# Will this change to a Trainium2 kernel pass its check?

The kernel runs 3 model parts in a row (gemma, jetmoe, whisper) on the 8 cores of one Trainium2 chip. It is written with Tile and Bass and kept as a source tree under src/, which a build step joins into one file. The check builds it, runs it in the instruction-level simulator with the race detector on, and compares the outputs with a reference. The source before the change passes.

## The change

~~~diff
--- a/src/schedule.py
+++ b/src/schedule.py
@@ -18,10 +18,12 @@
 from src.whisper.config import D as D_WHISPER
 from src.whisper.loads import load_first, load_third, second_loads
 from src.whisper.order import (
-    background, before_x, first_norm, first_residual, first_swap, mix, mlp_half as whisper_mlp, queries, scores, second_residual,
+    background, before_x, first_norm, first_residual, mix, mlp_half as whisper_mlp, queries, scores, second_residual,
     self_attention, spread_vectors,
 )
-from src.whisper.plan import open_exchange, place_first, place_late, place_middle, place_small, place_x
+from src.whisper.plan import (
+    open_exchange, open_first_exchange, place_first, place_late, place_middle, place_small, place_x,
+)
 def early_pieces(j, end, after=None):
     first = len(j.ring.slots)
     add_slots(j, end)
@@ -98,6 +100,7 @@
         hand_on(j, i)
     last_products(j, second_loads(w))
     place_small(w)
+    open_first_exchange(w)
     first_norm(w, banks)
     last_rows(j)
     load_third(w)
@@ -106,7 +109,6 @@
     collect_first(j)
     background(w)
 def whisper(j, w):
-    first_swap(w)
     self_attention(w, lambda: last_sums(j))
     end(j)
     place_late(w)
--- a/src/whisper/order.py
+++ b/src/whisper/order.py
@@ -38,13 +38,12 @@
     project_qkv(k, 1)
     out()
     evacuate_qk(k)
+    swap_c(k)
     project_qkv(k, 2)
     evacuate_v(k)
-def first_swap(k):
-    swap_c(k)
-    k.bg.run("T00 T01")
 def self_attention(k, meanwhile):
     run = k.bg.run
+    run("T00 T01")
     self_transposes(k)
     self_scores(k, 0)
     self_scores(k, 1)
@@ -56,28 +55,30 @@
     k.warm(1, 0)
     self_mix_o(k)
     gather_mix_o(k)
+    run("T20")
     self_transposes_c(k)
     self_scores(k, 2)
-    meanwhile()
+    run("T21")
     self_softmax(k, 2)
-    run("k_bias K00 K01 T20")
+    run("T30")
     self_mix_transpose(k, (2,))
     k.warm(1, 4)
     self_mix_c(k)
     gather_mix_c(k)
+    meanwhile()
     row_tables(k)
     clear_middle_head(k)
-    run("K10 K11 T21")
+    run("k_bias K00 K01 K10 K11 T31")
     k.stream.behind(k.middle[0], k.last)
 def first_residual(k):
     run = k.bg.run
     run("M0 own K20")
     k.res1 = residual(k, "residual", k.xb, 4, 0, "res1")
-    o_projection(k, lambda: run("K21 T30"), lambda: run("T31"))
+    o_projection(k, lambda: run("K21"), lambda: run("K30"))
     k.stream.behind(k.middle[1], k.sums_sent)
 def queries(k):
     bg = k.bg
-    bg.run("norms K30")
+    bg.run("norms")
     bg.run("T40 K31")
     fold_cq(k)
     bg.loads += k.late
@@ -134,6 +135,7 @@
     mlp(k)
     down(k)
     exchange_partials(k)
+    k.ex_first.settle()
     k.ex.settle()
     k.warm(6, 5)
     reduce_columns(k)
--- a/src/whisper/plan.py
+++ b/src/whisper/plan.py
@@ -62,6 +62,9 @@
     k.sel = m.tile("small", "sel", [120, 2, P])
     k.tok = m.tile("small", "tok", [120, 2, T])
     k.tokC = m.tile("small", "tokC", [120, TC])
+    k.qkc_in = m.tile("small", "qkc_in", [T, 2, 32])
+def open_first_exchange(k):
+    k.ex_first = k.net.open([k.qkc_in], sends=1, lanes=1)
 def place_late(k):
     m = k.map
     k.PT = m.tile("late1", "PT", [P, 12, 240])
@@ -89,7 +92,6 @@
     k.kcr = m.tile("kv", "kcr", [P, HF])
     k.vr = m.tile("kv", "vr", [P, NF, 192])
     k.vo = m.tile("kv", "vo", [P, NF, P])
-    k.qkc_in = m.tile("land", "qkc_in", [T, 2, 32])
     k.cqc = m.tile("land", "cqc", [T, 64])
     k.MO = m.tile("land", "MO", [P, N_CORES, T])
     k.MC = m.tile("land", "MC", [P, 2, T])
@@ -99,6 +101,6 @@
     k.ST1, k.ST2 = (m.tile("land", n, [T, N_CORES, 2], F32) for n in ("ST1", "ST2"))
     k.Y3 = m.tile("land", "Y3", [P, NK * T])
     k.OUT = m.tile("land", "OUT", [T, N_CORES, CW])
-    k.landing = [k.qkc_in, k.cqc, k.MO, k.MC, k.X1, k.kx, k.kcr, k.vr, k.vo, k.CO, k.CM, k.X2, k.ST1, k.ST2, k.Y3]
-    k.ex = k.net.open([*k.landing, k.OUT], sends=19, lanes=1, ledger=True)
+    k.landing = [k.cqc, k.MO, k.MC, k.X1, k.kx, k.kcr, k.vr, k.vo, k.CO, k.CM, k.X2, k.ST1, k.ST2, k.Y3]
+    k.ex = k.net.open([*k.landing, k.OUT], sends=18, lanes=1, ledger=True)
 
--- a/src/whisper/self_attn.py
+++ b/src/whisper/self_attn.py
@@ -58,5 +58,5 @@
     def moves(par):
         at = (128, 0)[par]
         return [(1, [(k.qkc_in[:, n, :], k.qk[:, n, at : at + 32])]) for n in range(2)]
-    k.ex.swap(moves).wait()
+    k.ex_first.swap(moves).wait()
 
~~~

## Review

The diff moves the tile qkc_in from the map region land to small, gives it its own exchange ex_first, and reorders runs of background pieces such as T20, T30 and K30. Where do src lines define or use ex_first-like exchanges, swap, settle, net.open, and the regions small and land?

~~~text
$ grep -rnE 'net\.open|\.settle\(|\.swap\(|"small"|"land"|qkc_in|def open|def swap|def settle|sends=' src
src/jetmoe/order.py:116:def settle(k):
src/jetmoe/order.py:117:    k.ex.settle()
src/jetmoe/plan.py:66:def open_exchange(k, *hand_over):
src/jetmoe/plan.py:68:    k.ex = k.net.open(landing, sends=3 + 2 * len(BATCHES) + len(hand_over) * 2, lanes=7)
src/whisper/cross_attn.py:107:def swap_cq(k):
src/whisper/cross_kv.py:77:def swap_k(k, lo, hi):
src/whisper/cross_kv.py:84:    k.ex.swap(moves).wait()
src/whisper/cross_kv.py:85:def swap_v(k, lo, hi):
src/whisper/cross_kv.py:92:    k.ex.swap(moves).wait()
src/whisper/order.py:93:    bg.settle()
src/whisper/order.py:99:    k.bg.settle()
src/whisper/order.py:103:    k.bg.settle()
src/whisper/order.py:137:    k.ex.settle()
src/whisper/plan.py:54:    k.hT = m.tile("small", "hT", [P, NK, T])
src/whisper/plan.py:55:    k.sP = m.tile("small", "sP", [T, 3, T])
src/whisper/plan.py:56:    k.qkT = m.tile("small", "qkT", [P, 2, T])
src/whisper/plan.py:57:    k.qkcT = m.tile("small", "qkcT", [64, 2, T])
src/whisper/plan.py:58:    k.sPT = [m.tile("small", f"sPT{n}", [T, 2 - n, T]) for n in range(2)]
src/whisper/plan.py:59:    k.mixO = m.tile("small", "mixO", [P, T])
src/whisper/plan.py:60:    k.mixC = m.tile("small", "mixC", [32, T])
src/whisper/plan.py:61:    k.s_mx, k.s_nm, k.s_sum, k.s_rl = (m.tile("small", "s_" + n, [T, 3], F32) for n in ("mx", "nm", "sum", "rl"))
src/whisper/plan.py:62:    k.sel = m.tile("small", "sel", [120, 2, P])
src/whisper/plan.py:63:    k.tok = m.tile("small", "tok", [120, 2, T])
src/whisper/plan.py:64:    k.tokC = m.tile("small", "tokC", [120, TC])
src/whisper/plan.py:86:def open_exchange(k):
src/whisper/plan.py:92:    k.qkc_in = m.tile("land", "qkc_in", [T, 2, 32])
src/whisper/plan.py:93:    k.cqc = m.tile("land", "cqc", [T, 64])
src/whisper/plan.py:94:    k.MO = m.tile("land", "MO", [P, N_CORES, T])
src/whisper/plan.py:95:    k.MC = m.tile("land", "MC", [P, 2, T])
src/whisper/plan.py:96:    k.X1, k.X2 = (m.tile("land", n, [P, NK, T]) for n in ("X1", "X2"))
src/whisper/plan.py:97:    k.CO = m.tile("land", "CO", [P, N_CORES, T])
src/whisper/plan.py:98:    k.CM = m.tile("land", "CM", [64, N_CORES, TC])
src/whisper/plan.py:99:    k.ST1, k.ST2 = (m.tile("land", n, [T, N_CORES, 2], F32) for n in ("ST1", "ST2"))
src/whisper/plan.py:100:    k.Y3 = m.tile("land", "Y3", [P, NK * T])
src/whisper/plan.py:101:    k.OUT = m.tile("land", "OUT", [T, N_CORES, CW])
src/whisper/plan.py:102:    k.landing = [k.qkc_in, k.cqc, k.MO, k.MC, k.X1, k.kx, k.kcr, k.vr, k.vo, k.CO, k.CM, k.X2, k.ST1, k.ST2, k.Y3]
src/whisper/plan.py:103:    k.ex = k.net.open([*k.landing, k.OUT], sends=19, lanes=1, ledger=True)
src/whisper/self_attn.py:22:        moves = [(ptc[0:32, n, :], k.qk[:, n, bass.ds(k.c_at, 32)]), (ptc[32:64, n, :], k.qkc_in[:, n, :])]
src/whisper/self_attn.py:57:def swap_c(k):
src/whisper/self_attn.py:60:        return [(1, [(k.qkc_in[:, n, :], k.qk[:, n, at : at + 32])]) for n in range(2)]
(58 lines in all)
~~~

The list placed qkc_in at src/whisper/plan.py:92 in land, and small at lines 54 to 64; net.open and swap themselves were not defined in those lines. From the diff's hunks in src/whisper/plan.py: which regions and tiles stand around small and kv?

~~~text
$ cat -n src/whisper/plan.py | sed -n '1,80p'
1	from src.common.arena import Space
2	from src.common.types import F32, N_CORES, P
3	from src.whisper.config import CW, D, HF, NF, NK, NM, T, TC, UP
4	def place_x(k):
5	    k.x_landing = k.map.tile("x", "x", [P, D])
6	    k.x = k.x_landing[0:T, :]
7	def place_first(k):
8	    m: Space = k.map
9	    k.w_qkv = [m.tile("load1", "w_" + n, [P, NK, CW]) for n in "qkv"]
10	    k.w_ck = [m.tile("load1", f"w_ck{n}", [P, 5, 320]) for n in range(2)]
11	    k.b_qkv = m.tile("load1", "b_qkv", [1, 3, CW])
12	    k.b_ck = m.tile("load1", "b_ck", [1, 320])
13	    k.rowsO = m.tile("load1", "rowsO", [3, CW])
14	    k.b_cq = m.tile("load1", "b_cq", [1, CW])
15	    k.mem = [m.tile("load2", f"mem{f}", [P, D]) for f in range(4)]
16	    k.b_cv = m.tile("load2", "b_cv", [1, 320])
17	    k.w_oO = m.tile("load3", "w_oO", [P, N_CORES, CW])
18	    k.w_oC = m.tile("load3", "w_oC", [P, 2, CW])
19	    k.rowsA = m.tile("load3", "rowsA", [2, D])
20	    k.rowsB = m.tile("load3", "rowsB", [4, D])
21	    k.b_qkvb = m.tile("keep", "b_qkvb", [T, 3, CW])
22	    k.lnA = m.tile("keep", "lnA", [P, NK, 2], F32)
23	    k.lnB = m.tile("keep", "lnB", [P, NK, 4])
24	    k.mask = m.tile("keep", "mask", [T, T])
25	    k.second = m.tile("keep", "second", [1, 2])
26	    k.eps = m.tile("keep", "eps", [P, 1], F32)
27	    k.QA, k.QB, k.QC = (m.tile("keep", n, [P, 120]) for n in ("QA", "QB", "QC"))
28	    k.every16 = m.tile("keep", "every16", [P, 16])
29	    k.b_ckf = m.tile("keep", "b_ckf", [P, 3], F32)
30	    k.b_cvb = m.tile("keep", "b_cvb", [P, 320])
31	    k.own = m.tile("keep", "own", [80, 2, 7], F32)
32	    k.xb = m.tile("keep", "xb", [80, 2, T], F32)
33	    k.upGB = m.tile("keep", "upGB", [P, NM, 2], F32)
34	    k.xn = m.tile("temp", "xn", [T, D])
35	    k.qk = m.tile("temp", "qk", [T, 2, CW])
36	    k.v = m.tile("temp", "v", [T, CW])
37	def place_middle(k):
38	    m = k.map
39	    k.mem += [m.tile("w_mid", f"mem{f}", [P, D]) for f in (4, 5)]
40	    k.w_cq = m.tile("w_mid", "w_cq", [P, NK, CW])
41	    k.w_cv = [m.tile("w_mid", f"w_cv{n}", [P, 5, 320]) for n in range(2)]
42	    k.w_coO = m.tile("w_mid", "w_coO", [P, N_CORES, CW])
43	    k.w_up = m.tile("w_up", "w_up", [P, NK, UP])
44	    k.w_coC = m.tile("w_up", "w_coC", [64, 4, CW])
45	    k.b_up = m.tile("w_up", "b_up", [1, UP])
46	    k.w_down = m.tile("w_down", "w_down", [P, NM, D])
47	    k.P = [m.tile(region, f"P{j}", [120, 2 * HF]) for j, region in enumerate(("w_up", "w_down"))]
48	    k.memT = m.tile("memT", "memT", [P, NK, HF])
49	    k.kn = m.tile("kv", "kn", [P, 2 * HF])
50	    k.vn = m.tile("kv", "vn", [P, NF, 320])
51	    k.kco = m.tile("kv", "kco", [P, HF])
52	def place_small(k):
53	    m = k.map
54	    k.hT = m.tile("small", "hT", [P, NK, T])
55	    k.sP = m.tile("small", "sP", [T, 3, T])
56	    k.qkT = m.tile("small", "qkT", [P, 2, T])
57	    k.qkcT = m.tile("small", "qkcT", [64, 2, T])
58	    k.sPT = [m.tile("small", f"sPT{n}", [T, 2 - n, T]) for n in range(2)]
59	    k.mixO = m.tile("small", "mixO", [P, T])
60	    k.mixC = m.tile("small", "mixC", [32, T])
61	    k.s_mx, k.s_nm, k.s_sum, k.s_rl = (m.tile("small", "s_" + n, [T, 3], F32) for n in ("mx", "nm", "sum", "rl"))
62	    k.sel = m.tile("small", "sel", [120, 2, P])
63	    k.tok = m.tile("small", "tok", [120, 2, T])
64	    k.tokC = m.tile("small", "tokC", [120, TC])
65	def place_late(k):
66	    m = k.map
67	    k.PT = m.tile("late1", "PT", [P, 12, 240])
68	    k.cq_rows = m.tile("late1", "cq_rows", [2, 2, CW])
69	    k.row_of = m.tile("late1", "row_of", [2, 2, T])
70	    k.cq_gb = m.tile("late1", "cq_gb", [T, 2, CW], F32)
71	    k.cq = m.tile("late1", "cq", [T, CW])
72	    k.c_mx, k.c_nm, k.c_rl = (m.tile("late1", n, [120, 2], F32) for n in ("c_mx", "c_nm", "c_rl"))
73	    k.c_sum = m.tile("late1", "c_sum", [120, 3], F32)
74	    k.c_R = m.tile("late1", "c_R", [120, 2, T])
75	    k.c_RC = m.tile("late1", "c_RC", [120, TC])
76	    k.norm = m.tile("late1", "norm", [P, T + TC], F32)
77	    k.cmixO = m.tile("late1", "cmixO", [P, T])
78	    k.cmixC = m.tile("late1", "cmixC", [64, TC])
79	    k.res3 = m.tile("late1", "res3", [T, CW], F32)
80	    k.spread3 = m.tile("late2", "spread3", [P, 2, T], F32)
~~~

The printed lines of the first grep hold none of src/schedule.py, so the order of stages outside the diff's hunks is still unseen. From the diff's hunks in src/schedule.py: which stage runs before open_first_exchange, where does open_exchange run, and what stands between first_norm and self_attention?

~~~text
$ cat -n src/schedule.py | sed -n '60,139p'
60	    place_last_bank(j)
61	    turn_half(j, 1, 1)
62	    shared_tile(j, 0)
63	    gather(j, 2)
64	    turn_half(j, 2, 0)
65	    shared_tile(j, 1)
66	    turn_half(j, 2, 1)
67	    end_gemma(g)
68	def jetmoe(g, j, w):
69	    store_gemma(g, range(NT - 1))
70	    look_back(g.nc, [g.out_all[NT - 1]])
71	    add_slots(j, RING)
72	    load_ring(j, EARLY, RING)
73	    store_gemma(g, [NT - 1])
74	    last_tiles(j)
75	    g.map.free("rows")
76	    j.map.free("hidden")
77	    fall_back(j)
78	    j.map.free("keep", "temp")
79	    place_x(w)
80	    gate_projection(j, w.x_landing)
81	    load_ring(j, RING, None)
82	    up_projection(j)
83	def jetmoe_to_whisper(j, w):
84	    def hand_on(k, i):
85	        cols = batch_columns(i)
86	        n = min(cols.stop, D_WHISPER) - cols.start
87	        if n > 0:
88	            to_everyone(k.ex, w.x_landing, slice(cols.start, cols.start + n), k.near[i][0:OWN:TB, 0, 0:n])
89	    rows(j)
90	    place_first(w)
91	    load_first(w)
92	    w.warm = Warm(w, j.warm.zeros)
93	    before_x(w)
94	    banks = [j.bank[b] for b in j.map.banks("turned")[1]]
95	    spread_vectors(w, banks)
96	    for i in range(LAST):
97	        sum_batch(j, i)
98	        hand_on(j, i)
99	    last_products(j, second_loads(w))
100	    place_small(w)
101	    first_norm(w, banks)
102	    last_rows(j)
103	    load_third(w)
104	    place_middle(w)
105	    open_exchange(w)
106	    collect_first(j)
107	    background(w)
108	def whisper(j, w):
109	    first_swap(w)
110	    self_attention(w, lambda: last_sums(j))
111	    end(j)
112	    place_late(w)
113	    first_residual(w)
114	    store(j, 0)
115	    queries(w)
116	    settle(j)
117	    scores(w)
118	    store(j, 1)
119	    store(j, 2)
120	    mix(w)
121	    second_residual(w)
122	    whisper_mlp(w)
123	def run_program(g, j, w):
124	    gemma(g, j)
125	    gemma_to_jetmoe(g, j)
126	    jetmoe(g, j, w)
127	    jetmoe_to_whisper(j, w)
128	    whisper(j, w)
~~~

The first grep pointed at bg.settle in src/whisper/order.py:93 to 103 and k.ex.settle at line 137. From the diff's hunks in src/whisper/order.py: in what order do the background pieces T20, T21, T30, T31, K00 to K31 run against the stages that use them?

~~~text
$ cat -n src/whisper/order.py | sed -n '1,80p'
1	from src.common.order import Background, look_back
2	from src.common.spread import feature_columns
3	from src.whisper.columns import co_projection, o_projection, residual
4	from src.whisper.config import CW, NK, T
5	from src.whisper.cross_attn import (
6	    cross_mix, cross_norm, cross_out, cross_q, cross_q_tiles, cross_qc_tile, cross_scores, cross_softmax,
7	    cross_spread, cross_transpose, fold_cq, spread_cq, swap_cq,
8	)
9	from src.whisper.cross_kv import kv_units, reads, swap_k, swap_v
10	from src.whisper.layer_norm import ln1_normalize, ln1_transpose
11	from src.whisper.loads import late_loads, middle_loads
12	from src.whisper.mlp import (
13	    down, exchange_partials, final_residual, fold_up, fold_up_columns, gather_output, mlp, reduce_columns, store,
14	)
15	from src.whisper.prologue import clear_middle_head, constants, core_registers, qkv_bias, residual_columns, row_tables
16	from src.whisper.self_attn import (
17	    evacuate_qk, evacuate_v, gather_mix_c, gather_mix_o, project_qkv, self_mix_c, self_mix_o, self_mix_transpose,
18	    self_scores, self_softmax, self_transposes, self_transposes_c, swap_c,
19	)
20	def before_x(k):
21	    k.nc.scalar.preload_act_table_set("natural_log_exp_and_others")
22	    constants(k)
23	    core_registers(k)
24	def spread_vectors(k, banks):
25	    a, b = (bank[:] for bank in banks)
26	    feature_columns(k, k.rowsA, k.lnA, a[:, 0 : 2 * NK].rearrange("p (a n) -> p a n", n=2))()
27	    qkv_bias(k, b[0:T, 0 : 3 * CW].rearrange("t (n c) -> t n c", n=3))
28	def background(k):
29	    k.bg = Background(k, kv_units(k), reads)
30	    k.late = late_loads(k)
31	    k.middle = middle_loads(k)
32	def first_norm(k, banks):
33	    k.warm(6, 0)
34	    ln1_normalize(k)
35	    ln1_transpose(k, banks)
36	    out = residual_columns(k)
37	    project_qkv(k, 0)
38	    project_qkv(k, 1)
39	    out()
40	    evacuate_qk(k)
41	    project_qkv(k, 2)
42	    evacuate_v(k)
43	def first_swap(k):
44	    swap_c(k)
45	    k.bg.run("T00 T01")
46	def self_attention(k, meanwhile):
47	    run = k.bg.run
48	    self_transposes(k)
49	    self_scores(k, 0)
50	    self_scores(k, 1)
51	    run("T10 T11")
52	    k.warm(2, 0)
53	    self_softmax(k, 0)
54	    self_softmax(k, 1)
55	    self_mix_transpose(k, (0, 1))
56	    k.warm(1, 0)
57	    self_mix_o(k)
58	    gather_mix_o(k)
59	    self_transposes_c(k)
60	    self_scores(k, 2)
61	    meanwhile()
62	    self_softmax(k, 2)
63	    run("k_bias K00 K01 T20")
64	    self_mix_transpose(k, (2,))
65	    k.warm(1, 4)
66	    self_mix_c(k)
67	    gather_mix_c(k)
68	    row_tables(k)
69	    clear_middle_head(k)
70	    run("K10 K11 T21")
71	    k.stream.behind(k.middle[0], k.last)
72	def first_residual(k):
73	    run = k.bg.run
74	    run("M0 own K20")
75	    k.res1 = residual(k, "residual", k.xb, 4, 0, "res1")
76	    o_projection(k, lambda: run("K21 T30"), lambda: run("T31"))
77	    k.stream.behind(k.middle[1], k.sums_sent)
78	def queries(k):
79	    bg = k.bg
80	    bg.run("norms K30")
~~~

The stage order is now known: in src/schedule.py place_small stands at line 100, open_exchange at 105, and meanwhile is last_sums at 110; pieces come from kv_units in src/whisper/cross_kv.py and Background in src/common/order.py. Where are last_sums, end and kv_units defined?

~~~text
$ grep -rnE 'def last_sums|def end\(|class |def kv_units|def reads|def tile\(|def free\(|def open|def swap|def settle|def wait|small|def last_rows|def collect_first|Network|Exchange|\.ledger|lanes' src
src/jetmoe/order.py:104:def last_rows(k):
src/jetmoe/order.py:108:def collect_first(k):
src/jetmoe/order.py:111:def last_sums(k):
src/jetmoe/order.py:114:def end(k):
src/jetmoe/order.py:116:def settle(k):
src/jetmoe/plan.py:66:def open_exchange(k, *hand_over):
src/jetmoe/plan.py:68:    k.ex = k.net.open(landing, sends=3 + 2 * len(BATCHES) + len(hand_over) * 2, lanes=7)
src/jetmoe/routed.py:9:class Pipeline:
src/jetmoe/routed.py:25:class Projection:
src/whisper/cross_attn.py:107:def swap_cq(k):
src/whisper/cross_kv.py:60:def reads(name, pending):
src/whisper/cross_kv.py:62:def kv_units(k):
src/whisper/cross_kv.py:77:def swap_k(k, lo, hi):
src/whisper/cross_kv.py:85:def swap_v(k, lo, hi):
src/whisper/plan.py:52:def place_small(k):
src/whisper/plan.py:54:    k.hT = m.tile("small", "hT", [P, NK, T])
src/whisper/plan.py:55:    k.sP = m.tile("small", "sP", [T, 3, T])
src/whisper/plan.py:56:    k.qkT = m.tile("small", "qkT", [P, 2, T])
src/whisper/plan.py:57:    k.qkcT = m.tile("small", "qkcT", [64, 2, T])
src/whisper/plan.py:58:    k.sPT = [m.tile("small", f"sPT{n}", [T, 2 - n, T]) for n in range(2)]
src/whisper/plan.py:59:    k.mixO = m.tile("small", "mixO", [P, T])
src/whisper/plan.py:60:    k.mixC = m.tile("small", "mixC", [32, T])
src/whisper/plan.py:61:    k.s_mx, k.s_nm, k.s_sum, k.s_rl = (m.tile("small", "s_" + n, [T, 3], F32) for n in ("mx", "nm", "sum", "rl"))
src/whisper/plan.py:62:    k.sel = m.tile("small", "sel", [120, 2, P])
src/whisper/plan.py:63:    k.tok = m.tile("small", "tok", [120, 2, T])
src/whisper/plan.py:64:    k.tokC = m.tile("small", "tokC", [120, TC])
src/whisper/plan.py:86:def open_exchange(k):
src/whisper/plan.py:103:    k.ex = k.net.open([*k.landing, k.OUT], sends=19, lanes=1, ledger=True)
src/whisper/self_attn.py:57:def swap_c(k):
src/schedule.py:24:from src.whisper.plan import open_exchange, place_first, place_late, place_middle, place_small, place_x
src/schedule.py:100:    place_small(w)
src/gemma/order_mlp.py:36:    k.ex_hid = k.net.open(k.hid.values(), sends=12, lanes=5)
src/gemma/order_mlp.py:84:def end(k):
src/gemma/plan.py:63:def open_early(k):
src/gemma/plan.py:65:    k.ex = k.net.open(landing, sends=24, lanes=6)
src/gemma/plan.py:77:    k.ex_out = k.net.open([k.rows["z"], *k.out_all], sends=8, lanes=8)
src/gemma/loads.py:24:    small = [(k.g2_raw[:, i], as_row(ins[name])) for i, name in enumerate(("g_a2", "g_m2"))]
src/gemma/loads.py:25:    small.append((k.gm_raw[:], by_partition(ins["g_m"][0:256])))
src/gemma/loads.py:26:    small.append((k.gr_raw[:], ins["g_m"][256:288].rearrange("(i j) -> i j", j=2)))
src/gemma/loads.py:30:    loads += [Load([k.g2_raw, k.gm_raw, k.gr_raw], small), wq, wo]
(87 lines in all)
~~~

The printed imports in src/whisper/order.py:1 point at Background in src/common/order.py, and the diff moves the pieces T00, T01, T20 to T31, k_bias, K00, K01 and K30 between its run sites. How does run order and settle the pieces, and what bound does it put on pieces in flight?

~~~text
$ cat -n src/common/order.py | sed -n '1,75p'
1	from concourse import mybir
2	from src.common.types import P
3	def run(steps, count=None):
4	    while count is None or count > 0:
5	        try:
6	            next(steps)
7	        except StopIteration:
8	            return
9	        if count is not None:
10	            count -= 1
11	def start_after(tc, what, earlier, reason="keep bulk loads out of the exchange's way"):
12	    data = mybir.DependencyInfo(mybir.DependencyClass.Sync, mybir.DependencyReason.DATA)
13	    tc.add_manual_dep(what, earlier.ins.name, data, reason=reason)
14	def ignore(tc, later, earlier, reason):
15	    for one in earlier:
16	        tc.declare_no_dep(later.ins, one.ins, reason=reason)
17	def look_back(nc, tiles):
18	    nc.sync.keepalive_nop([nc.sync.lower_ap(tile[:]) for tile in tiles])
19	WIDTH = 512
20	def make_zeros(k, region):
21	    zeros = k.map.tile(region, "zeros", [P, WIDTH])
22	    k.nc.vector.memset(zeros[:], 0.0)
23	    return zeros
24	class Warm:
25	    def __init__(self, k, zeros, place=None):
26	        self.k, self.zeros = k, zeros
27	        self.place = place or (lambda bank: k.map.bank(bank, [P, WIDTH]))
28	    def __call__(self, count, bank):
29	        out, zeros = self.place(bank), self.zeros
30	        for _ in range(count):
31	            self.k.nc.tensor.matmul(out[:], zeros[:, 0:P], zeros[:], start=True, stop=True)
32	class Background:
33	    def __init__(self, k, units, needs):
34	        self.k, self.units, self.needs = k, units, needs
35	        self.evacuate, self.pending = None, ""
36	        self.loads = []
37	    def run(self, names, load=True):
38	        for name in names.split():
39	            assert not self.pending or not self.needs(name, self.pending), (name, self.pending)
40	            after = self.units.pop(name)()
41	            self.settle()
42	            self.evacuate, self.pending = after, name
43	            if self.loads and load:
44	                self.k.stream.behind([self.loads.pop(0)], self.k.last)
45	    def settle(self):
46	        if self.evacuate:
47	            self.evacuate()
48	        self.evacuate, self.pending = None, ""
~~~

The printed imports in src/whisper/order.py:9 point at kv_units in src/whisper/cross_kv.py for pieces T20 to T31 and K00 to K31, and the grep showed swaps at lines 84 and 92. Which banks and which tiles do those pieces use, and what do K pieces require before them?

~~~text
$ cat -n src/whisper/cross_kv.py | sed -n '1,80p'
1	from itertools import count
2	from src.common.matmul import accumulate, affine, copy, turn
3	from src.common.types import ACT, ALU, BF16, DVE, P, ts
4	from src.whisper.config import HF, NF, NK
5	from src.whisper.prologue import vector_units
6	def transpose(k, f, half):
7	    def unit():
8	        pt = k.map.bank("memT", [P, 5, P], BF16, turn=half)
9	        k.last = turn(k.nc, k.const.ident, [(pt[:, a, :], k.mem[f][:, 5 * half + a :: NK]) for a in range(5)])
10	        dst = k.memT[:, 5 * half : 5 * half + 5, ts(f, P)]
11	        return lambda: copy(k.nc, (DVE, ACT)[half], dst, pt[:])
12	    return unit
13	def k_heads(k, f, n, bank):
14	    cell = {}
15	    dst, bias = k.kn[:, HF * n + 128 * f : HF * n + 128 * f + 128], k.b_ckf[:, n : n + 1]
16	    cols = slice(192 * n, 192 * n + 128)
17	    def multiply(half):
18	        pairs = [(k.w_ck[half][:, a, cols], k.memT[:, 5 * half + a, ts(f, P)]) for a in range(5)]
19	        k.last = accumulate(k.nc, cell["ps"][:], pairs, first=half == 0, last=half == 1)
20	    def first():
21	        cell["ps"] = bank([P, P])
22	        multiply(0)
23	    def second():
24	        multiply(1)
25	        ps = cell["ps"]
26	        if n == 0:
27	            return lambda: k.nc.vector.tensor_scalar(out=dst, in0=ps[:], scalar1=bias, scalar2=None, op0=ALU.add)
28	        return lambda: affine(k.nc, ACT, dst, ps[:], 1.0, bias)
29	    def whole():
30	        first()
31	        return second()
32	    return first, second, whole
33	def k_middle(k, f, bank):
34	    def unit():
35	        ps = bank([P, P])
36	        for a in range(NK):
37	            for b in range(2):
38	                k.nc.tensor.matmul(
39	                    ps[64 * b : 64 * b + 64, :], lhsT=k.w_ck[a // 5][:, a % 5, 128:192],
40	                    rhs=k.memT[:, a, ts(f + b, P)], start=a == 0, stop=a == NK - 1,
41	                )
42	        def out():
43	            for b in range(2):
44	                half = slice(64 * b, 64 * b + 64)
45	                affine(k.nc, ACT, k.kco[0:64, ts(f + b, P)], ps[half, :], 1.0, k.b_ckf[half, 2:3])
46	        return out
47	    return unit
48	def v_frames(k, f, bank):
49	    cell = {}
50	    def pairs(half):
51	        return [(k.memT[:, 5 * half + a, ts(f, P)], k.w_cv[half][:, a, :]) for a in range(5)]
52	    def first():
53	        cell["ps"] = bank([P, 320])
54	        k.last = accumulate(k.nc, cell["ps"][:], pairs(0), last=False)
55	    def second():
56	        ps = cell["ps"]
57	        k.last = accumulate(k.nc, ps[:], pairs(1), first=False)
58	        return lambda: k.nc.vector.tensor_tensor(out=k.vn[:, f, :], in0=ps[:], in1=k.b_cvb[:], op=ALU.add)
59	    return first, second
60	def reads(name, pending):
61	    return pending[0] == "T" and name[0] != "T" and pending[1] == name[1]
62	def kv_units(k):
63	    k.kv_banks, turns = "kv", count()
64	    def bank(shape):
65	        return k.map.bank(k.kv_banks, shape, turn=next(turns))
66	    units = vector_units(k, bank)
67	    for f in range(NF):
68	        v = v_frames(k, f, bank)
69	        for n in range(2):
70	            units[f"T{f}{n}"] = transpose(k, f, n)
71	            for part, unit in zip(("a", "b", ""), k_heads(k, f, n, bank)):
72	                units[f"K{f}{n}{part}"] = unit
73	            units[f"V{f}{n}"] = v[n]
74	        if f % 2 == 0:
75	            units[f"M{f}"] = k_middle(k, f, bank)
76	    return units
77	def swap_k(k, lo, hi):
78	    at = slice(128 * lo, 128 * hi)
79	    def moves(par):
80	        other = (1 - par) * HF
~~~

The lines of src/whisper/cross_kv.py:8 showed transpose pieces taking the bank memT by turn and lines 64-65 the bank kv; Background checks pending pieces at line 39. Which lines of src set the banks memT, kv and scores?

~~~text
$ grep -rnE 'memT"|"kv"|memT=|kv=|land=|small=|def bank|def banks|class Space|class Net|class Map|Space\(|\.net = |import.*[Nn]et|\.bank\(|kv_banks|\.place\(' src
src/jetmoe/route.py:41:    k.route_ps = k.map.bank("route", [P, 512])
src/jetmoe/plan.py:46:    k.bank = [None, *(m.bank("all", [P, 512], turn=i) for i in range(1, N_BANKS))]
src/jetmoe/plan.py:48:    k.bank[0] = k.map.bank("all", [P, 512])
src/whisper/cross_attn.py:11:    rows = k.map.bank("cq_rows", [2, CW])
src/whisper/cross_attn.py:20:    ps = k.map.bank("cq_gb", [T, 2, CW])
src/whisper/cross_attn.py:26:    ps = k.map.bank("cq", [T, CW])
src/whisper/cross_attn.py:33:    pt = k.map.bank("cqT", [P, T], BF16)
src/whisper/cross_attn.py:40:    ptc = k.map.bank("cqcT", [64, TC])
src/whisper/cross_attn.py:44:    s = k.map.bank("cross_scores", [120, 3, 512], turn=j)
src/whisper/cross_attn.py:63:    pp = k.map.bank("cross_pT", [P, 6, 120], BF16, turn=2 * j + g)
src/whisper/cross_attn.py:82:    so = k.map.bank("norm", [P, T + TC])
src/whisper/cross_attn.py:89:        k.oT = k.map.bank("cross_mix", [P, T])
src/whisper/cross_attn.py:90:        k.oC = k.map.bank("cross_mix", [64, TC], turn=1)
src/whisper/cross_kv.py:8:        pt = k.map.bank("memT", [P, 5, P], BF16, turn=half)
src/whisper/cross_kv.py:63:    k.kv_banks, turns = "kv", count()
src/whisper/cross_kv.py:64:    def bank(shape):
src/whisper/cross_kv.py:65:        return k.map.bank(k.kv_banks, shape, turn=next(turns))
src/whisper/prologue.py:48:    pt = k.map.bank("x_own", [80, 2, T], BF16)
src/whisper/mlp.py:13:        ps = k.map.bank("up_rows", [2, cols.stop - cols.start], turn=n)
src/whisper/mlp.py:18:    ps = k.map.bank("upgb", [P, NM, 2])
src/whisper/mlp.py:24:    ups = [k.map.bank("up", [P, T], turn=m) for m in range(NM)]
src/whisper/mlp.py:62:    dn = [k.map.bank("down", [P, hi - lo, T], turn=b) for b, (lo, hi) in enumerate(PARTS)]
src/whisper/mlp.py:87:    pt = k.map.bank("x2T", [T, 2, 80])
src/whisper/mlp.py:94:    ps = k.map.bank("reduce", [T, CW])
src/whisper/order.py:95:    k.kv_banks = "kv_last"
src/whisper/plan.py:48:    k.memT = m.tile("memT", "memT", [P, NK, HF])
src/whisper/plan.py:49:    k.kn = m.tile("kv", "kn", [P, 2 * HF])
src/whisper/plan.py:50:    k.vn = m.tile("kv", "vn", [P, NF, 320])
src/whisper/plan.py:51:    k.kco = m.tile("kv", "kco", [P, HF])
src/whisper/plan.py:88:    k.kx = m.tile("kv", "kx", [P, HF])
src/whisper/plan.py:89:    k.kcr = m.tile("kv", "kcr", [P, HF])
src/whisper/plan.py:90:    k.vr = m.tile("kv", "vr", [P, NF, 192])
src/whisper/plan.py:91:    k.vo = m.tile("kv", "vo", [P, NF, P])
src/whisper/columns.py:24:    yps = [k.map.bank("columns", [80, T], turn=m) for m in range(2)]
src/whisper/self_attn.py:9:        k.qk_ps = k.map.bank("qk", [T, 2, CW])
src/whisper/self_attn.py:10:        k.v_ps = k.map.bank("v", [T, CW])
src/whisper/self_attn.py:20:    ptc = k.map.bank("qkcT", [64, 2, T], BF16)
src/whisper/self_attn.py:28:    k.s_ps.append(k.map.bank("self_scores", [T, T], turn=h))
src/whisper/self_attn.py:44:    mo = k.map.bank("self_mix", [P, 2, T])
src/whisper/self_attn.py:50:    mc = k.map.bank("self_mix", [32, T])
(73 lines in all)
~~~

That list did not show where bank names are assigned to PSUM banks; it did show memT, self_scores, columns, cq_rows and kv as names passed to map.bank. Which lines under src/common assign these banks and the SBUF regions small, land, late1, kv and memT, and who shares them?

~~~text
$ grep -rnE 'memT|self_scores|small|late1|land\b|kv_last|cq_rows|columns|self_mix|qkcT|shared|turned|def |w_mid|load2|\bkv\b' src/common/plan.py
4:def _stack(base, sizes):
10:def _end(spans, name):
34:def _slots(*places):
39:    "shared": (_GEMMA["work"][0], 16896),
59:def _on(name, offset, size):
64:    "load2": _on("hs_all", 0, 11264),
65:    "load3": _on("shared", 8192, 8704),
68:    "w_mid": _on("slot5", 0, 18432),
71:    "memT": _on("slot9", 0, 16384),
72:    "kv": _on("routed", 0, 16384),
73:    "land": _on("slot0", 0, 16384),
74:    "small": _on("slot2", 0, 8192),
76:    "late1": _on("rows", 0, 12288),
112:        "x_turned": (6, 0),
113:        "shared": (0, 0, 6, 0),
114:        "shared_turned": (6, 7),
115:        "shared_rows": (6, 7),
119:        "turned": ((6, 7), (6, 7), (6, 7), (6, 7)),
127:        "qkcT": 7,
128:        "self_scores": (6, 5, 7),
130:        "self_mix": 5,
131:        "memT": (0, 1),
132:        "kv": (2, 3, 4),
133:        "kv_last": (6, 7),
134:        "columns": (5, 6),
136:        "cq_rows": 0,
~~~

The table put memT on banks 0 and 1 and slot9, kv on 2 to 4, columns on 5 and 6, cq_rows on 0, small on slot2. Hazards: bank 4 warmed before meanwhile, slot2 reused by qkc_in, exchange counts, a pending piece's bank. From last_sums in src/jetmoe/order.py:111: which PSUM banks or tiles does it still read?

~~~text
$ cat -n src/jetmoe/order.py | sed -n '62,126p'
62	    k.hs.append(shared_activate(k, b))
63	def last_tiles(k):
64	    last = TB - 1
65	    k.tc.mark_branch_hint_location("dense", "LikelyTaken", engines=FETCHING)
66	    norm_scale(k, last - 1)
67	    gather(k, last)
68	    for h in range(2):
69	        turn_half(k, last, h)
70	    norm_scale(k, last)
71	    slot_scales_prepare(k, 0, last)
72	    slot_scales_prepare(k, last, TB)
73	    shared_tile(k, last - 1, scaled=True)
74	    slot_scales(k)
75	    evacuate_gathered(k, (ND - 1, *range(0, 4)))
76	    shared_products(k, last)
77	    evacuate_gathered(k, range(4, BLOCKS_BEFORE))
78	    for b in range(last):
79	        shared_turn(k, b, k.hs[b])
80	    keep_own_rows(k)
81	def fall_back(k):
82	    with k.tc.If(k.overflows > 0, label="dense"):
83	        dense(k)
84	def gate_projection(k, *hand_over):
85	    place_experts(k)
86	    k.p = Pipeline(k)
87	    open_exchange(k, *hand_over)
88	    gate_section(k, k.p)
89	def up_projection(k):
90	    arrivals = shared_gather(k)
91	    place_routed(k)
92	    up_section(k, k.p)
93	    for arrival in arrivals:
94	        arrival.wait()
95	    place_send(k)
96	def rows(k):
97	    down_section(k, k.p)
98	    k.map.free("sg", "hs_all")
99	    shared_rows_exchange(k)
100	    k.arrivals = [send_rows(k, i) for i in range(LAST)]
101	def last_products(k, beside):
102	    last_products_section(k, k.p, beside)
103	    k.map.free(*(f"slot{i}" for i in range(RING)))
104	def last_rows(k):
105	    last_windows_section(k, k.p)
106	    k.map.free("routed")
107	    k.arrivals.append(send_rows(k, LAST))
108	def collect_first(k):
109	    for i in range(LAST):
110	        collect(k, i)
111	def last_sums(k):
112	    sum_batch(k, LAST)
113	    collect(k, LAST)
114	def end(k):
115	    k.map.free("rows", "early", "arrive")
116	def settle(k):
117	    k.ex.settle()
118	    k.ex.settle_root()
~~~

Those lines show last_sums as sum_batch and collect, and the ring slots freed at line 103 before place_small, but not which banks sum_batch touches. From sum_batch, k.near and net.open with sends, lanes and ledger: which lines compute the last sums, and where are open, swap, settle and the counts defined?

~~~text
$ grep -rnE 'def sum_batch|\.near\b|ledger|lanes\b|def (open|swap|settle|settle_root|warm)\(|sends\b|\.swap\(|self\.(sends|sent|due|left)\b|sums_sent|k\.arrive|"sums?"|alloc_semaphore|"self_(mix_)?(pT|T)"|"self_pT' src
src/jetmoe/config.py:35:CUT_BANKS, TURN_BANKS, SUM_BANKS = (BANKS["jetmoe"][name] for name in ("cut", "turned", "sums"))
src/jetmoe/route.py:62:    sums = tile("route", "sums", [P, 2], F32)
src/jetmoe/order.py:116:def settle(k):
src/jetmoe/plan.py:53:    k.near, k.far = [], []
src/jetmoe/plan.py:56:        k.near.append(m.tile("near", f"near{i}", [P, in_sbuf // 2, n]))
src/jetmoe/plan.py:57:        k.far.append([k.nc.dram_tensor(f"far{i}", [rows, n], k.near[i].dtype)] if rows else [])
src/jetmoe/plan.py:67:    landing = [k.hs_all, k.sx[0:OWN, :], *k.y_recv, *k.near, *(far for fars in k.far for far in fars), *hand_over]
src/jetmoe/plan.py:68:    k.ex = k.net.open(landing, sends=3 + 2 * len(BATCHES) + len(hand_over) * 2, lanes=7)
src/jetmoe/combine.py:50:        copy(k.nc, DVE if name == "vector" else ACT, k.near[in_batch(g)[0]][0:OWN, 0, cols], ob)
src/jetmoe/combine.py:51:def sum_batch(k, i):
src/jetmoe/combine.py:59:    near, far = k.near[i], k.far[i]
src/jetmoe/combine.py:69:    near = [(out[b, 0:n, :].rearrange("(a q) f -> q a f", q=2 * QOWN), k.near[i][b:P:TB, :, :]) for b in range(TB)]
src/whisper/cross_kv.py:84:    k.ex.swap(moves).wait()
src/whisper/cross_kv.py:92:    k.ex.swap(moves).wait()
src/whisper/order.py:77:    k.stream.behind(k.middle[1], k.sums_sent)
src/whisper/order.py:130:    k.stream.behind(k.bg.loads, k.sums_sent)
src/whisper/plan.py:61:    k.s_mx, k.s_nm, k.s_sum, k.s_rl = (m.tile("small", "s_" + n, [T, 3], F32) for n in ("mx", "nm", "sum", "rl"))
src/whisper/plan.py:103:    k.ex = k.net.open([*k.landing, k.OUT], sends=19, lanes=1, ledger=True)
src/whisper/columns.py:40:    k.sums_sent = k.ex.last_send
src/whisper/self_attn.py:42:    turn_out(k, "self_pT", DVE, k.sPT[len(heads) == 1][:], [k.sP[:, h, :] for h in heads])
src/whisper/self_attn.py:61:    k.ex.swap(moves).wait()
src/schedule.py:88:            to_everyone(k.ex, w.x_landing, slice(cols.start, cols.start + n), k.near[i][0:OWN:TB, 0, 0:n])
src/gemma/order_mlp.py:36:    k.ex_hid = k.net.open(k.hid.values(), sends=12, lanes=5)
src/gemma/plan.py:65:    k.ex = k.net.open(landing, sends=24, lanes=6)
src/gemma/plan.py:77:    k.ex_out = k.net.open([k.rows["z"], *k.out_all], sends=8, lanes=8)
src/common/order.py:45:    def settle(self):
src/common/plan.py:120:        "sums": ({"vector": 0, "scalar": 1}, {"vector": 2, "scalar": 3}, {"vector": 2}, {"scalar": 3}),
src/common/plan.py:129:        "self_pT": 6,
src/common/ring.py:47:        self.left, self.pieces = [per_piece] * count, []
src/common/ring.py:55:        self.left[i] -= 1
src/common/ring.py:56:        return [] if self.left[i] else [self.ring.freed]
src/common/exchange.py:26:    def open(self, outs, sends, lanes, ledger=False):
src/common/exchange.py:27:        block = Block(self, f"stream{self.opened % self.STREAMS}", outs, sends, lanes, ledger, first=not self.opened)
src/common/exchange.py:33:    def __init__(self, net, stream, outs, sends, lanes, ledger, first):
src/common/exchange.py:34:        self.net, self.nc, self.ledger = net, net.nc, ledger
src/common/exchange.py:35:        n = RING if first else sends + lanes
src/common/exchange.py:40:        slots = list(self.cc.sems)[n - sends - lanes :]
src/common/exchange.py:41:        self.arrivals, self.lanes = slots[:sends], slots[sends:]
src/common/exchange.py:52:        if self.ledger:
src/common/exchange.py:53:            return self.lanes[0]
(49 lines in all)
~~~

The sums banks at src/common/plan.py:120 are 0 to 3, so warm on bank 4 misses them. src/common/exchange.py:27 numbers the stream by self.opened modulo STREAMS, and ex_first adds one opening while the jetmoe exchange is unsettled. What is STREAMS, and what do open, swap and wait do with a stream's counts and slots?

~~~text
$ cat -n src/common/exchange.py | sed -n '1,80p'
1	import concourse.bass as bass
2	from concourse.kernels.custom_comms import collective
3	from src.common.topology import Topology
4	from src.common.types import ALL, ALU, POOL, as_ap
5	RING = 42
6	EVERY_PAIR = 16
7	def _dims(n):
8	    return " ".join("abcd"[:n])
9	def slots(n):
10	    return dict(repeat=f"R p {_dims(n)} -> S p R {_dims(n)}")
11	def stacked(n):
12	    return dict(repeat=f"R p {_dims(n)} -> S (R p) {_dims(n)}")
13	def dealt(n):
14	    return dict(rearrange=f"R (S p) {_dims(n)} -> S (R p) {_dims(n)}")
15	class Arrival:
16	    def __init__(self, block, slot, count, landing):
17	        self.block, self.slot, self.count, self.landing = block, slot, count, landing
18	    def wait(self):
19	        self.block.cc.wait_inc(self.slot, self.count, acquire=self.landing)
20	class Exchange:
21	    STREAMS = 4
22	    def __init__(self, tc):
23	        self.tc, self.nc = tc, tc.nc
24	        self.topology = Topology(tc)
25	        self.opened = 0
26	    def open(self, outs, sends, lanes, ledger=False):
27	        block = Block(self, f"stream{self.opened % self.STREAMS}", outs, sends, lanes, ledger, first=not self.opened)
28	        self.opened += 1
29	        return block
30	    def sum_to_owners(self, parts, mine):
31	        collective(self.tc, "ReduceScatter", ALU.add, ALL, ins=[parts], outs=[mine])
32	class Block:
33	    def __init__(self, net, stream, outs, sends, lanes, ledger, first):
34	        self.net, self.nc, self.ledger = net, net.nc, ledger
35	        n = RING if first else sends + lanes
36	        self.block = net.tc.collective(
37	            replica_groups=ALL, shared_outs=[as_ap(o) for o in outs], sems=n, stream=stream
38	        )
39	        self.cc = self.block.__enter__()
40	        slots = list(self.cc.sems)[n - sends - lanes :]
41	        self.arrivals, self.lanes = slots[:sends], slots[sends:]
42	        self.unread = []
43	        self.unread_by_root = []
44	    @property
45	    def last_send(self):
46	        return self.cc.last_trigger
47	    def _sent(self):
48	        if self.block is not None:
49	            self.block.__exit__(None, None, None)
50	            self.block = None
51	    def _lane(self):
52	        if self.ledger:
53	            return self.lanes[0]
54	        lane = self.lanes.pop(0)
55	        self.lanes.append(lane)
56	        while any(u[0] is lane for u in self.unread):
57	            self._settle_oldest()
58	        return lane
59	    def everyone(self, dst, src, tracked=False, **pattern):
60	        slot, how = self.arrivals.pop(0), {}
61	        if not tracked:
62	            lane = how["local_sem"] = self._lane()
63	            self.unread.append((lane, self.nc.gpsimd.remote_dma_broadcast_local_sem_inc, [src]))
64	        count = self.cc.remote_dma_broadcast_einops(dst, src, remote_sem=slot, **how, **pattern)
65	        self._sent()
66	        return Arrival(self, slot, count, [dst])
67	    def both(self, piece):
68	        return self.swap(lambda parity: [(flip, [piece(parity)]) for flip in (1, 0)])
69	    def swap(self, moves):
70	        slot, lane, topology = self.arrivals.pop(0), self._lane(), self.net.topology
71	        for arm, rank in topology.arms(POOL):
72	            chosen, transfers = moves(rank % 2), []
73	            for n, (flip, pieces) in enumerate(chosen):
74	                peer = topology.peer(arm, rank ^ flip).pa
75	                to = [([src], [bass.Dst(dst, rid=peer.rid, pnc=peer.pnc, write_sem=slot.sem)]) for dst, src in pieces]
76	                mask = topology.share(arm, rank ^ flip, n, len(chosen))
77	                copy = dict(pieces=to, alu_op=bass.HOSTGEN_ALU_COPY)
78	                transfers.append(bass.RemoteDMATransfer(dma_engine_mask=mask, **copy))
79	            self.cc.remote_dma_fused(transfers, local_sem=lane)
80	        every = [piece for parity in range(2) for _, pieces in moves(parity) for piece in pieces]
~~~

STREAMS is 4 at src/common/exchange.py:21, and a non-ledger swap takes its own slot and lane at line 70, so two slots suffice for ex_first; wait_inc names the slot. What settle and the library do with a stream's counts was not printed.

## Verdict

1. The change gives qkc_in its own exchange, opened before w.ex, sends it before project_qkv(2), runs T20 to T31 earlier and last_sums later.
2. Memory: qkc_in was in land on slot0 and is now in small on slot2. src/jetmoe/order.py:103 frees the ring slots inside last_products, before place_small. The size 8192 likely holds it; T and TC were not read.
3. Exchange: ex_first has one slot and one lane (src/common/exchange.py:40-41, 70), the swap waits on that slot, and w.ex drops from 19 sends to 18. STREAMS is 4, so one more opening likely leaves w.ex off the unsettled jetmoe exchange's stream. The library's semaphore limits and settle were not read, so this stays open and weighs most.
4. Bank turns: memT is on banks 0 and 1. Background.run settles the previous piece after each new unit, and T11, T20, T21, T30, T31 alternate, so no piece takes the bank of a pending one. K31 settles T40 before fold_cq, whose cq_rows is bank 0.
5. The assertion in Background.run (src/common/order.py:39), which calls reads: T30 is pending before k_bias and T31 before M0, and reads matches neither pair; K30 comes after T31 is settled.
6. last_sums: the sums table gives banks 0 to 3 and ends on bank 3. Before it come warm on bank 4 and T pieces on banks 0 and 1, which T00 to T11 already used. The kv pieces stay after it.
7. The pieces keep their guards, so the kernel likely passes.

Forecast: passes.

## The check

~~~text
tile_stack_gemma_jetmoe_whisper_b.py: 50 modules, 3283 lines
Relative error of output 0 in the simulator: 7.878e-03
Relative error of output 1 in the simulator: 8.922e-03
Relative error of output 2 in the simulator: 1.004e-02
1 passed
~~~

## What the pass rests on

The check printed 1 passed with three relative errors and no race. The printed table gives memT banks 0 and 1 and cq_rows bank 0, and K31 follows T40 just before fold_cq in the diff. What stands in queries after that run, and which later call evacuates the pending piece?

~~~text
$ cat -n src/whisper/order.py | sed -n '70,110p'
70	    clear_middle_head(k)
71	    run("k_bias K00 K01 K10 K11 T31")
72	    k.stream.behind(k.middle[0], k.last)
73	def first_residual(k):
74	    run = k.bg.run
75	    run("M0 own K20")
76	    k.res1 = residual(k, "residual", k.xb, 4, 0, "res1")
77	    o_projection(k, lambda: run("K21"), lambda: run("K30"))
78	    k.stream.behind(k.middle[1], k.sums_sent)
79	def queries(k):
80	    bg = k.bg
81	    bg.run("norms")
82	    bg.run("T40 K31")
83	    fold_cq(k)
84	    bg.loads += k.late
85	    bg.run("T41 M2")
86	    spread_cq(k)
87	    bg.run("K40")
88	    swap_k(k, 0, 4)
89	    bg.run("T50 T51 K41")
90	    cross_q(k)
91	    bg.run("K50 K51 M4 v_bias", load=False)
92	    swap_cq(k)
93	    cross_q_tiles(k)
94	    bg.settle()
95	    swap_k(k, 4, 6)
96	    k.kv_banks = "kv_last"
97	    k.res2 = residual(k, "residual2", k.x1f, 5, 2, "res2", more=6)
98	def value(k, f, load=True):
99	    k.bg.run("V%d0 V%d1" % (f, f), load=load)
100	    k.bg.settle()
101	    swap_v(k, f, f + 1)
102	def scores(k):
103	    k.bg.run("V00 V01 V10 V11")
104	    k.bg.settle()
105	    swap_v(k, 0, 2)
106	    cross_scores(k, 0)
107	    cross_qc_tile(k)
108	    cross_softmax(k, 0)
109	    value(k, 2)
110	    cross_scores(k, 1)
~~~

Those lines show fold_cq at line 83 directly after T40 K31, and T41 M2 at line 85; Background.settle runs only with a following piece or a settle call such as line 94. From the bank name cq_rows at src/whisper/cross_attn.py:11: what does fold_cq write into bank 0, and which engine evacuates it?

~~~text
$ cat -n src/whisper/cross_attn.py | sed -n '1,42p'
1	import concourse.bass as bass
2	from src.common.exchange import slots
3	from src.common.matmul import accumulate, copy, product, scaled_sum, turn
4	from src.common.norms import exponentials, negative_max
5	from src.common.spread import split
6	from src.common.types import ACT, ALU, BF16, DVE, F32, P
7	from src.whisper.config import CW, HF, NA, NB, NK, SCALE, T, TC
8	from src.whisper.layer_norm import token_stats
9	def fold_cq(k):
10	    nc = k.nc
11	    rows = k.map.bank("cq_rows", [2, CW])
12	    pairs = [(k.lnB[:, a, 0:2], k.w_cq[:, a, :]) for a in range(NK)]
13	    k.last = accumulate(nc, rows[:], pairs + [(k.second[:], k.b_cq[:])])
14	    full = k.map.tile("late1", "cq_full", [2, CW], F32)
15	    copy(nc, DVE, full[:], rows[:])
16	    split(nc, k.cq_rows[:, 0, :], k.cq_rows[:, 1, :], full[:])
17	    for n in range(2):
18	        copy(nc, DVE, k.row_of[:, n, :], k.const.ident[0:2, n : n + 1].broadcast_to([2, T]))
19	def spread_cq(k):
20	    ps = k.map.bank("cq_gb", [T, 2, CW])
21	    for n in range(2):
22	        accumulate(k.nc, ps[:, n, :], [(k.row_of[:, n, :], k.cq_rows[:, part, :]) for part in range(2)])
23	    copy(k.nc, ACT, k.cq_gb[:], ps[:])
24	def cross_q(k):
25	    nc = k.nc
26	    ps = k.map.bank("cq", [T, CW])
27	    accumulate(nc, ps[:], [(k.X1[:, a, :], k.w_cq[:, a, :]) for a in range(NK)])
28	    nmean, rstd = token_stats(k, k.ST1, "ln2")
29	    tmp = k.map.tile("late1", "cq_tmp", [T, CW], F32)
30	    scaled_sum(nc, tmp[:], k.cq_gb[:, 0, :], nmean, ps[:])
31	    scaled_sum(nc, k.cq[:], tmp[:], rstd, k.cq_gb[:, 1, :])
32	def cross_q_tiles(k):
33	    pt = k.map.bank("cqT", [P, T], BF16)
34	    turn(k.nc, k.const.ident, [(pt[:], k.cq[:, bass.ds(k.o_at, 128)])])
35	    for tile, n, cols in ((k.QA, NA, slice(0, NA)), (k.QB, NB, slice(NA, T))):
36	        for h in range(2):
37	            p = slice(64 * h, 64 * h + 64)
38	            copy(k.nc, DVE, tile[p, n * h : n * h + n], pt[p, cols])
39	def cross_qc_tile(k):
40	    ptc = k.map.bank("cqcT", [64, TC])
41	    product(k.nc, ptc[:], k.cqc[:], k.const.ident[:T, bass.ds(k.t_at, TC)])
42	    copy(k.nc, DVE, k.QC[0:64, 2 * NB : 120], ptc[:])
~~~

The bank table lines for cq_gb and cq were not all printed, and T40's bank 0 evacuation would move behind fold_cq if K31 moved. How does the map's bank method make a tile in a PSUM bank?

~~~text
$ grep -rnE 'def (bank|banks|tile|free|_place|place)\(|release|PSUM|psum|turn\b.*=|alloc|def __init__' src/common/arena.py
11:    def __init__(self, sbuf, psum):
12:        self.sbuf, self.psum = sbuf, psum
25:    def tile(self, layer, region, name, shape, dtype):
32:        return self.sbuf.tile(list(shape), dtype, name=f"{layer}_{name}", offset=start + used)
33:    def bank(self, layer, bank, shape, dtype, name):
36:        return self.psum.tile(list(shape), dtype, name=f"{layer}_{name}_{self.bank_tiles}", offset=bank * BANK_BYTES)
38:    def __init__(self, arena, layer):
40:    def tile(self, region, name, shape, dtype=BF16):
44:    def free(self, *regions):
47:    def banks(self, what):
49:    def bank(self, what, shape, dtype=F32, turn=0):
~~~

fold_cq allocates bank 0, and its DVE copy would stand ahead of T40's DVE copy if K31 came later; src/common/arena.py:36 places a psum tile at an explicit offset. How do the libraries handle a tile placed over an older one?

~~~text
$ grep -rnE 'offset=|overlap|deadlocked waiting for tile|tile slot|potentially conflicting|last (use|access|read)' lib/concourse/tile.py
(library or docs, not printed)
~~~

That search in lib/concourse/tile.py did not show how a tile placed over an older one waits. The printed order is T40, K31, fold_cq. What does the check report when K31 no longer settles T40 before fold_cq takes bank 0?

K31 after T40 makes Background.settle issue T40's DVE copy out of bank 0 before fold_cq takes the same bank 0 as cq_rows (src/common/plan.py:131 and 136). The change moves K30 ahead and leaves this piece to separate them. With K31 behind fold_cq, the cq_rows matmuls likely wait for bank 0 to be released by T40's copy, which then follows fold_cq's own DVE copy of cq_rows, so the two likely wait on each other.

~~~diff
--- a/src/whisper/order.py
+++ b/src/whisper/order.py
@@ -79,10 +79,10 @@
 def queries(k):
     bg = k.bg
     bg.run("norms")
-    bg.run("T40 K31")
+    bg.run("T40")
     fold_cq(k)
     bg.loads += k.late
-    bg.run("T41 M2")
+    bg.run("K31 T41 M2")
     spread_cq(k)
     bg.run("K40")
     swap_k(k, 0, 4)
~~~

Tile's scheduler likely refuses the kernel at the build with a deadlock: the cq_rows tile of fold_cq waits for the slot of T40's memT tile in bank 0, whose copy stands behind fold_cq's copy on DVE.

~~~text
tile_stack_gemma_jetmoe_whisper_b.py: 50 modules, 3283 lines
E   concourse.bass_interp.DeadlockException: Deadlock detected!
E   Tile whisper_cq_rows_156_8747 (needed by I-8748, InstMatmult from src/common/matmul.py:4) is waiting for a slot of tag 'offset=0 bytes=2048 bufs=1 align_bytes=32' of pool 'psum' (bufs=1); all of that tag's slots are held by whisper_memT_155_8740.
E   If the tiles on a line above must be live at the same time, raise bufs= for their tag or give some of them another tag.
E   If tiles on the same bytes must be live at the same time, give one of them other bytes, for example with offset= or a larger ring window.
Core 0 deadlocked waiting for tile slot whisper_cq_rows_156_8747 (space=PSUM, bytes=262144, tag=Some("offset=0 bytes=2048 bufs=1 align_bytes=32_psum_98")) in I-8748
(cores stuck: [0]; every core's waits and its program are in check.log)
1 failed
~~~

## Why

The changed kernel passed. In src/whisper/order.py it moves K30 ahead but leaves K31 between T40 and fold_cq, as before. T40 fills a memT tile in PSUM bank 0, the bank of cq_rows (src/common/plan.py:131 and 136). Background.run issues the next piece, then settles the pending one, so K31 brings out T40's DVE copy before fold_cq. With K31 moved behind fold_cq, that copy came after fold_cq's own DVE copy of cq_rows, and Tile's scheduler reported a deadlock at the build: whisper_cq_rows waited for a slot held by whisper_memT. The runs do not isolate the earlier swap of qkc_in, its own exchange or the later last_sums.

With K31 between T40 and fold_cq the kernel passed, before and after the change; with fold_cq directly after T40 and K31 behind it, the build deadlocked on bank 0.

Read before the verdict: src/whisper/plan.py:1-80, src/schedule.py:60-139, src/whisper/order.py:1-80, src/common/order.py:1-75, src/whisper/cross_kv.py:1-80, src/jetmoe/order.py:62-126, src/common/exchange.py:1-80.
